# Will this change to a Trainium2 kernel pass its check?

The kernel runs 3 model parts in a row (gemma, jetmoe, whisper) on the 8 cores of one Trainium2 chip. It is written with Tile and Bass and kept as a source tree under src/, which a build step joins into one file. The check builds it, runs it in the instruction-level simulator with the race detector on, and compares the outputs with a reference. The source before the change passes.

## The change

~~~diff
--- a/src/jetmoe/plan.py
+++ b/src/jetmoe/plan.py
@@ -42,7 +42,7 @@
 DOWN_BANKS = ((0, 3), (3, 3), (6, 2), (8, 2), (10, 3), (13, 3))
 CUT_BANKS = ({DVE: 0, ACT: 1}, {DVE: 2, ACT: 3}, {DVE: 4}, {ACT: 5})
 TURN_BANKS = ((6, 7), (0, 1), (2, 3), (4, 5))
-SUM_BANKS = ({DVE: 2, ACT: 3}, {DVE: 6, ACT: 7}, {ACT: 0}, {ACT: 1})
-LATE_BANKS = (0, 1)
+SUM_BANKS = ({DVE: 2, ACT: 3}, {DVE: 6, ACT: 7}, {ACT: 6}, {ACT: 7})
+LATE_BANKS = (6, 7)
 LATE, KEPT = ("own", "small", "y_recv_last", "y_send_last"), ("near", "next", "own_last")
 
--- a/src/whisper/body.py
+++ b/src/whisper/body.py
@@ -24,7 +24,7 @@
     play(k, order, STAGES, background=k.bg)
 def first_residual(k):
     k.res1 = residual(k, k.xb, 4, 0, "x1")
-    o_projection(k, lambda: play_units(k, "K21 T30"), lambda: play_units(k, "T31"))
+    o_projection(k, lambda: play_units(k, "K40 T50"), lambda: play_units(k, "T51"))
 def second_residual(k):
     k.res2 = residual(k, k.x1f, 5, 2, "x2", more=6)
 def load_middle(k, n):
@@ -50,13 +50,14 @@
 def self_attention(k, finish):
     k.nc.scalar.preload_act_table_set("natural_log_exp_and_others")
     k.lnA, out = feature_columns(k, "tokens", k.rowsA, "lnA", "lnA", F32, NK)
+    play_units(k, "k_bias T00 T01 T10 K00 T11 K01 K10 K11 settle")
     ln1_normalize(k)
     out()
     next_loads(k)
-    keep_warm(k, 5, 4)
-    ln1_transpose(k)
     finish()
     keep_warm(k, 2, 4)
+    ln1_transpose(k)
+    keep_warm(k, 4, 4)
     constants(k)
     qkv_bias(k)
     out = residual_columns(k)
@@ -66,22 +67,21 @@
     more_constants(k)
     evacuate_qk(k)
     order = """
-        swap_c project:2 turn T00 T01 scores:0 scores:1 take_v k_bias K00a K01a warm:2:0 softmax:0 softmax:1
-        turn_p:0:1 warm:1:0 mix:0:1 gather_O K00b turn_c T10 scores:2 T11 softmax:2 K01b T20 turn_p:2 warm:1:4
-        mix:2 gather_C
+        swap_c project:2 turn T20 T21 scores:0 scores:1 take_v M0 softmax:0 softmax:1 K20 turn_p:0:1 warm:1:0 mix:0:1
+        gather_O T30 turn_c T31 scores:2 K21 softmax:2 K30 K31 turn_p:2 warm:1:4 mix:2 gather_C
     """
     play_units(k, order)
 def keys(k):
     k.vn = k.tile("w_out", "vn", [128, NF, 320])
     k.late = late_weights(k)
     order = """
-        row_tables late_constants K10 K11 T21 load_middle:0 M0 own K20 residual1 norms K30 load_middle:1
-        T40 K31 fold_cq
+        row_tables late_constants M2 load_middle:0 T40 T41 own residual1 norms load_middle:1 K41 fold_cq
     """
     play_units(k, order)
     k.bg.loads += k.late
+    k.bg.rate = 2
     order = """
-        T41 M2 spread_cq K40 swap_k:0:4 T50 T51 K41 cross_q K50- K51- M4- v_bias- swap_cq q_tiles settle swap_k:4:6
+        K50 spread_cq swap_k:0:4 K51 M4 cross_q v_bias- swap_cq q_tiles settle swap_k:4:6
     """
     play_units(k, order)
     k.kv_banks[:] = KV_BANKS[1]
--- a/src/whisper/loads.py
+++ b/src/whisper/loads.py
@@ -44,15 +44,15 @@
     mid = ins["w_o"][:, :].rearrange("(i r) c -> i r c", r=320)[:, 128:192].rearrange("i (s q) c -> i s (q c)", q=2)
     w_o = [Load([k.w_oO], [(k.w_oO[:, 0::2], wo[0:128]), (k.w_oO[:, 1::2], wo[192:320])])]
     w_o += [load(k.w_oC, mid, k.w_oC[:].rearrange("p q c -> p (q c)"))]
-    k.stream.section("ld_whisper", [*qkv, mem(0), *halves(k.w_ck, wck), mem(1)], in_flight=lambda i: 1)
-    k.next_loads = [*w_o, mem(2), mem(3)]
-    k.middle_loads = [[mem(4), mem(5)], halves(k.w_cv, wcv)]
+    k.stream.section("ld_whisper", [mem(0), *halves(k.w_ck, wck), mem(1), *qkv, mem(2)])
+    k.next_loads = [mem(3), *w_o, mem(4), mem(5)]
+    k.middle_loads = [[], halves(k.w_cv, wcv)]
 def next_loads(k):
     k.stream.section("ld_whisper2", k.next_loads, after=k.mark["x"], in_flight=lambda i: IN_FLIGHT)
 def late_weights(k):
     ins = k.ins
     k.w_cq = k.tile("w_cq", "w_cq", [P, NK, CW])
-    k.middle_loads[0].insert(1, load(k.w_cq, runs(ins["w_cq"][:, :])))
+    k.middle_loads[0].append(load(k.w_cq, runs(ins["w_cq"][:, :])))
     k.w_coO = k.tile("w_out", "w_coO", [P, N_CORES, CW])
     k.w_coC = k.tile("w_out", "w_coC", [64, 4, CW])
     wco = ins["w_co"][:, :].rearrange("(i r) c -> r i c", r=320)
~~~

## Review

The diff moves K, T and M units in src/whisper/body.py and calls play_units ahead of ln1_normalize, before constants and qkv_bias. Which functions in body.py surround those calls, and in what order do normalisation, transposes, loads and the o_projection stand?

~~~text
$ cat -n src/whisper/body.py | sed -n '1,80p'
1	from src.common.exchange import open_exchange
2	from src.common.hw import F32
3	from src.common.order import play
4	from src.common.products import keep_warm
5	from src.common.vectors import feature_columns
6	from src.whisper.columns import residual, residual_columns
7	from src.whisper.config import NF, NK
8	from src.whisper.cross_attn import (
9	    co_projection, cross_mix, cross_norm, cross_out, cross_scores, cross_softmax, cross_spread, cross_transpose,
10	    gather_cmix,
11	)
12	from src.whisper.cross_kv import kv_units, swap_k, swap_v
13	from src.whisper.cross_q import cross_q, cross_q_tiles, cross_qc_tile, fold_cq, spread_cq, swap_cq
14	from src.whisper.loads import first_loads, first_vectors, late_weights, next_loads, small_loads
15	from src.whisper.mlp import exchange_partials, final_residual, fold_up, gather_output, mlp, reduce_columns
16	from src.whisper.plan import KV_BANKS
17	from src.whisper.self_attn import (
18	    evacuate_qk, evacuate_v, gather_mixC, gather_mixO, ln1_normalize, ln1_transpose, o_projection, project_qkv,
19	    self_mix, self_mix_transpose, self_scores, self_softmax, self_transposes, self_transposes_c, swap_c,
20	)
21	from src.whisper.vectors import constants, late_constants, mask, more_constants, qkv_bias, row_tables
22	SENDS = 20
23	def play_units(k, order):
24	    play(k, order, STAGES, background=k.bg)
25	def first_residual(k):
26	    k.res1 = residual(k, k.xb, 4, 0, "x1")
27	    o_projection(k, lambda: play_units(k, "K21 T30"), lambda: play_units(k, "T31"))
28	def second_residual(k):
29	    k.res2 = residual(k, k.x1f, 5, 2, "x2", more=6)
30	def load_middle(k, n):
31	    k.stream.behind(k.middle_loads[n], k.bg.last)
32	def settle_units(k):
33	    k.bg.settle()
34	STAGES = dict(
35	    warm=keep_warm, more_constants=more_constants, row_tables=row_tables, late_constants=late_constants,
36	    swap_c=swap_c, project=project_qkv, take_v=evacuate_v, turn=self_transposes, turn_c=self_transposes_c,
37	    scores=self_scores, softmax=self_softmax, turn_p=self_mix_transpose, mix=self_mix, gather_O=gather_mixO,
38	    gather_C=gather_mixC, residual1=first_residual, residual2=second_residual, load_middle=load_middle,
39	    settle=settle_units, fold_cq=fold_cq, spread_cq=spread_cq, cross_q=cross_q, swap_cq=swap_cq, swap_k=swap_k,
40	    q_tiles=cross_q_tiles, qc_tile=cross_qc_tile, swap_v=swap_v, cross_scores=cross_scores,
41	    cross_softmax=cross_softmax, norm=cross_norm, turn_cross=cross_transpose, spread_norm=cross_spread,
42	)
43	def first_stages(k):
44	    first_vectors(k)
45	    small_loads(k)
46	def connect(k):
47	    received = k.received_tiles()
48	    k.ex = open_exchange(k, received, SENDS, 1, "b", patient=False)
49	    k.seen = [t for t in received if t is not k.OUT]
50	def self_attention(k, finish):
51	    k.nc.scalar.preload_act_table_set("natural_log_exp_and_others")
52	    k.lnA, out = feature_columns(k, "tokens", k.rowsA, "lnA", "lnA", F32, NK)
53	    ln1_normalize(k)
54	    out()
55	    next_loads(k)
56	    keep_warm(k, 5, 4)
57	    ln1_transpose(k)
58	    finish()
59	    keep_warm(k, 2, 4)
60	    constants(k)
61	    qkv_bias(k)
62	    out = residual_columns(k)
63	    project_qkv(k, 0)
64	    project_qkv(k, 1)
65	    out()
66	    more_constants(k)
67	    evacuate_qk(k)
68	    order = """
69	        swap_c project:2 turn T00 T01 scores:0 scores:1 take_v k_bias K00a K01a warm:2:0 softmax:0 softmax:1
70	        turn_p:0:1 warm:1:0 mix:0:1 gather_O K00b turn_c T10 scores:2 T11 softmax:2 K01b T20 turn_p:2 warm:1:4
71	        mix:2 gather_C
72	    """
73	    play_units(k, order)
74	def keys(k):
75	    k.vn = k.tile("w_out", "vn", [128, NF, 320])
76	    k.late = late_weights(k)
77	    order = """
78	        row_tables late_constants K10 K11 T21 load_middle:0 M0 own K20 residual1 norms K30 load_middle:1
79	        T40 K31 fold_cq
80	    """
~~~

body.py shows play_units going through STAGES with background k.bg, ln1_normalize before ln1_transpose, constants and qkv_bias after them; the changed call stands before all. Line 12 imports kv_units from src/whisper/cross_kv.py. What do the units K, T and M read, and on which banks?

~~~text
$ cat -n src/whisper/cross_kv.py | sed -n '1,80p'
1	from src.common.hw import ACT, ALU, BF16, DVE, F32, P, ts
2	from src.common.order import Background
3	from src.common.products import accumulate, combine, take, take_shifted, transpose_all
4	from src.common.vectors import feature_blocks
5	from src.whisper.config import HF, NF, NK
6	from src.whisper.plan import KV_BANKS
7	from src.whisper.vectors import vector_units
8	def frames(f):
9	    return slice(P * f, P * f + P)
10	def transposes(k, f, half):
11	    def unit():
12	        ps = k.psum("memT", [P, 5, P], BF16, half)
13	        mem = feature_blocks(k.mem[f][:], NK)[:, ts(half, 5), :]
14	        last = transpose_all(k.nc, k.c.ident[:], [(ps[:, a, :], mem[:, a, :]) for a in range(5)])
15	        dst = k.memT[:, 5 * half : 5 * half + 5, frames(f)]
16	        return last, lambda: take(k.nc, (DVE, ACT)[half], dst, ps[:])
17	    return unit
18	def k_heads(k, f, n, bank):
19	    cell = {}
20	    dst, bias = k.kn[:, HF * n + P * f : HF * n + P * f + P], k.b_ckf[:, n : n + 1]
21	    cols = slice(192 * n, 192 * n + 128)
22	    def multiply(half):
23	        pairs = [(k.w_ck[half][:, a, cols], k.memT[:, 5 * half + a, frames(f)]) for a in range(5)]
24	        return accumulate(k.nc, cell["ps"][:], pairs, start=half == 0, stop=half == 1)
25	    def first():
26	        cell["ps"] = k.psum(bank(), [P, P])
27	        return multiply(0), None
28	    def second():
29	        last, ps = multiply(1), cell["ps"]
30	        return last, lambda: take_shifted(k.nc, (DVE, ACT)[n], dst, ps[:], bias)
31	    def whole():
32	        first()
33	        return second()
34	    return first, second, whole
35	def k_middle(k, f, bank):
36	    def unit():
37	        ps = k.psum(bank(), [P, P])
38	        for a in range(NK):
39	            for b in range(2):
40	                k.nc.tensor.matmul(
41	                    ps[64 * b : 64 * b + 64, :], lhsT=k.w_ck[a // 5][:, a % 5, 128:192],
42	                    rhs=k.memT[:, a, frames(f + b)], start=a == 0, stop=a == NK - 1,
43	                )
44	        def out():
45	            for b in range(2):
46	                rows = slice(64 * b, 64 * b + 64)
47	                take_shifted(k.nc, ACT, k.kco[0:64, frames(f + b)], ps[rows, :], k.b_ckf[rows, 2:3])
48	        return None, out
49	    return unit
50	def v_frames(k, f, bank):
51	    cell = {}
52	    def multiply(half):
53	        pairs = [(k.memT[:, a, frames(f)], k.w_cv[a // 5][:, a % 5, :]) for a in range(5 * half, 5 * half + 5)]
54	        return accumulate(k.nc, cell["ps"][:], pairs, start=half == 0, stop=half == 1)
55	    def first():
56	        cell["ps"] = k.psum(bank(), [P, 320])
57	        return multiply(0), None
58	    def second():
59	        last, ps = multiply(1), cell["ps"]
60	        return last, lambda: combine(k.nc, k.vn[:, f, :], ps[:], k.b_cvb[:], ALU.add)
61	    return first, second
62	def kv_units(k):
63	    k.kco = k.tile("vectors", "kco", [P, HF])
64	    k.b_ckf = k.tile("vectors", "b_ckf", [P, 3], F32)
65	    k.kv_banks = list(KV_BANKS[0])
66	    def bank():
67	        k.kv_banks.append(k.kv_banks.pop(0))
68	        return k.kv_banks[-1]
69	    units = dict(zip(("k_bias", "norms", "own", "v_bias"), vector_units(k, bank)))
70	    for f in range(NF):
71	        v = v_frames(k, f, bank)
72	        for n in range(2):
73	            units[f"T{f}{n}"] = transposes(k, f, n)
74	            for part, unit in zip(("a", "b", ""), k_heads(k, f, n, bank)):
75	                units[f"K{f}{n}{part}"] = unit
76	            units[f"V{f}{n}"] = v[n]
77	        if f % 2 == 0:
78	            units[f"M{f}"] = k_middle(k, f, bank)
79	    return Background(k.stream, units, reads)
80	def reads(name):
~~~

cross_kv.py shows T units use a memT bank and k.c.ident, K units take the next bank of k.kv_banks and bias k.b_ckf, and kv_units returns Background imported from src/common/order.py on line 2. How does Background order and place units and their load waits, and what do settle, last and rate do?

~~~text
$ cat -n src/common/order.py | sed -n '1,80p'
1	def run(steps, count=None):
2	    while count is None or count > 0:
3	        try:
4	            next(steps)
5	        except StopIteration:
6	            return
7	        if count is not None:
8	            count -= 1
9	def play(k, order, stages, steps=(), background=None):
10	    for word in order.split():
11	        name, *args = word.rstrip("*-").split(":")
12	        if name in steps:
13	            run(steps[name], None if word.endswith("*") else 1)
14	        elif background is not None and name in background.units:
15	            background.unit(name, load=not word.endswith("-"))
16	        else:
17	            stages[name](k, *(int(arg) if arg.isdigit() else arg for arg in args))
18	class Background:
19	    def __init__(self, stream, units, reads):
20	        self.stream, self.units, self.reads = stream, units, reads
21	        self.evacuate, self.pending, self.last = None, None, None
22	        self.loads, self.rate = [], 1
23	    def unit(self, name, load=True):
24	        assert self.pending not in self.reads(name), (self.pending, name)
25	        last, evacuate = self.units.pop(name)()
26	        self.settle()
27	        self.evacuate, self.pending, self.last = evacuate, name, last or self.last
28	        if self.loads and load:
29	            self.stream.behind(self.loads[: self.rate], self.last)
30	            del self.loads[: self.rate]
31	    def settle(self):
32	        if self.evacuate:
33	            self.evacuate()
34	        self.evacuate, self.pending = None, None
~~~

order.py lines 23 to 34 show that evacuations lag by one unit and that line 24 asserts on a pending input; loads go behind last, up to rate. vector_units for k_bias, norms, own, v_bias comes from src/whisper/vectors.py by cross_kv.py line 7. What does k_bias read, and is it made by constants, qkv_bias or an earlier function?

~~~text
$ cat -n src/whisper/vectors.py | sed -n '1,80p'
1	import concourse.bass as bass
2	from src.common.constants import mask_later, where
3	from src.common.hw import ACT, ALU, AX, BF16, DVE, F32, P
4	from src.common.products import product, take
5	from src.common.vectors import feature_columns, spread
6	from src.whisper.config import CW, NA, NB, NK, T, TC
7	def mask(k):
8	    pool, k.mask = k.nc.gpsimd, k.tile("tokens", "mask", [T, T])
9	    pool.memset(k.mask[:], 0.0)
10	    mask_later(pool, k.mask[:])
11	def constants(k):
12	    nc = k.nc
13	    k.second = k.tile("tokens", "second", [1, 2])
14	    nc.vector.memset(k.second[:, 0:1], 0.0)
15	    nc.vector.memset(k.second[:, 1:2], 1.0)
16	    k.QA, k.QB, k.QC = (k.tile("tokens", n, [P, 120]) for n in ("QA", "QB", "QC"))
17	    for t in (k.QA, k.QB, k.QC):
18	        nc.vector.memset(t[:], 0.0)
19	def more_constants(k):
20	    k.every16 = k.tile("tokens", "every16", [P, 16])
21	    with k.nc.allow_low_precision("sums of one 1 and zeros"):
22	        k.nc.vector.tensor_reduce(
23	            out=k.every16[:], in_=k.c.ident[:].rearrange("p (r s) -> p s r", s=16), axis=AX, op=ALU.add
24	        )
25	def late_constants(k):
26	    for t in (k.kco, k.kcr):
27	        k.nc.gpsimd.memset(t[64:128, :], 0.0)
28	    k.mark["cleared"] = k.nc.gpsimd.memset(k.OUT[:], 0.0)
29	def row_tables(k):
30	    pool = k.nc.gpsimd
31	    k.sel = k.tile("tokens", "sel", [120, 2, P])
32	    k.tok = k.tile("tokens", "tok", [120, 2, T])
33	    k.tokC = k.tile("tokens", "tokC", [120, TC])
34	    pool.memset(k.sel[:], 1.0)
35	    pool.memset(k.tok[:], 0.0)
36	    pool.memset(k.tokC[:], 0.0)
37	    for j, n in enumerate((NA, NB)):
38	        where(pool, k.sel[:, j, 0:64], ALU.is_ge, 0.0, n - 1, -1, 0)
39	        where(pool, k.sel[:, j, 64:128], ALU.is_ge, 0.0, -n, 1, 0)
40	        cols = k.tok[:, j, 0:NA] if j == 0 else k.tok[:, j, NA:T]
41	        where(pool, cols, ALU.not_equal, 1.0, 0, 1, -1)
42	        where(pool, cols, ALU.not_equal, 1.0, -n, 1, -1)
43	    where(pool, k.tokC[:], ALU.not_equal, 1.0, -2 * NB, 1, -1)
44	def qkv_bias(k):
45	    ps = spread(k, k.b_qkv[:], "b_qkv", n=T)
46	    k.b_qkvb = k.tile("tokens", "b_qkv_bc", [T, 3, CW])
47	    take(k.nc, ACT, k.b_qkvb[:], ps[:])
48	def own_columns(k, m):
49	    return bass.ds(k.col0 + m, CW // 2, 2)
50	def vector_units(k, bank):
51	    nc, ident = k.nc, k.c.ident
52	    def k_bias():
53	        ps = k.psum(bank(), [P, 3])
54	        one = k.c.ones[0:1, 0:1]
55	        for n in range(2):
56	            product(nc, ps[:, n : n + 1], k.b_ck[:, 192 * n : 192 * n + 128], one)
57	        for lo in (0, 64):
58	            product(nc, ps[lo : lo + 64, 2:3], k.b_ck[:, 128:192], one)
59	        return None, lambda: take(nc, DVE, k.b_ckf[:], ps[:])
60	    def norms():
61	        k.lnB, out = feature_columns(k, "tokens", k.rowsB, "lnB", bank(), BF16, NK)
62	        return None, out
63	    def own():
64	        ps = k.psum(bank(), [80, 2, 7])
65	        for m in range(2):
66	            product(nc, ps[:, m, 0:4], k.rowsB[:, own_columns(k, m)], ident[:4, :4])
67	            product(nc, ps[:, m, 4:7], k.rowsO[:, m::2], ident[:3, :3])
68	        k.own = k.tile("tokens", "own", [80, 2, 7], F32)
69	        return None, lambda: take(nc, DVE, k.own[:], ps[:])
70	    def v_bias():
71	        ps = spread(k, k.b_cv[:], bank())
72	        k.b_cvb = k.tile("w_out", "b_cv_bc", [P, 320])
73	        return None, lambda: take(nc, ACT, k.b_cvb[:], ps[:])
74	    return k_bias, norms, own, v_bias
~~~

k_bias reads k.b_ck and k.c.ones through product and takes a bank() tile; none of these names is set by constants or qkv_bias on lines 11 to 47. Line 6 of cross_kv.py imports KV_BANKS from src/whisper/plan.py. Which banks do memT, K units, lnA and b_qkv use?

~~~text
$ cat -n src/whisper/plan.py | sed -n '1,80p'
1	from src.common.arena import SLOT, area
2	REGIONS = dict(
3	    frames=area("D3"),
4	    memT=area("H0"),
5	    w_cv=area("D2", SLOT, 6400),
6	    frames_last=area("D0", 4768, SLOT),
7	    w_v=area("D2", 0, 3840),
8	    more=area("D2", 3840, 4352),
9	    vectors=area("F", 0, 11264),
10	    w_cq=area("H2", 19520, 3200),
11	    w_out=area("H1"),
12	    w_down=area("C", 0, 12800),
13	    probs=area("D1"),
14	    far=area("F G", 13920, 10656),
15	    near=area("A B", 0, 5120),
16	    tokens=area("H2", 0, 19520),
17	    x1=area("C", 12800, 5184),
18	    x2=area("D0", 4768 + SLOT, 5472),
19	)
20	BANKS = dict(
21	    lnA=5, hT=7, hT_act=5, b_qkv=2, x_columns=3, qk=6, v=7, qkT=5, qkcT=7, scores=(6, 5, 7), pT=6, mix=5,
22	    x_new=(5, 6), gram=7,
23	    memT=(0, 1), cq_rows=0, cq_spread=5, cq=7, cqT=7, cqcT=5,
24	    cross_scores=(0, 3), cross_pT=(0, 1, 3, 4), norm=0, cross_mix=(2, 5),
25	    up_rows=4, up=(0, 1, 2, 3, 4), down=(7, 5, 0), token_row=6, x_rows=7, reduced=4,
26	)
27	KV_BANKS = ([2, 3, 4], [6, 7])
~~~

Whisper plan lines 20 to 27 put memT on banks 0 and 1, lnA on 5, K units on 2, 3, 4. Hazard A: own, vectors.py line 69, writes k.own in a lagged evacuation, and the diff removes K20 between own and residual1. Does residual, imported by body.py line 6, read k.own before its own units run?

~~~text
$ cat -n src/whisper/columns.py | sed -n '1,60p'
1	from src.common.hw import ALU, DVE, F32
2	from src.common.norms import rsqrt_by_exp, sum_of_parts, variance_of_sums
3	from src.common.products import combine, scaled_sum, take, take_scaled, take_shifted, turned
4	from src.whisper.config import D, EPS, T
5	from src.whisper.vectors import own_columns
6	def residual_columns(k):
7	    ps = turned(k, "x_columns", [k.x[:, own_columns(k, m)] for m in range(2)])
8	    k.xb = k.tile("tokens", "xb", [80, 2, T], F32)
9	    return lambda: take(k.nc, DVE, k.xb[:], ps[:])
10	def residual(k, res, bias, gain, name, more=None):
11	    nc, own = k.nc, lambda m, n: k.own[:, m, n : n + 1]
12	    scaled = k.tile(name, name + "_g", [80, 2, T], F32)
13	    for m in range(2):
14	        take_shifted(nc, DVE, res[:, m, :], res[:, m, :], own(m, bias))
15	        take_scaled(nc, DVE, scaled[:, m, :], res[:, m, :], own(m, gain))
16	    final = res
17	    if more is not None:
18	        final = k.tile(name, name + "_final", [80, 2, T], F32)
19	        for m in range(2):
20	            take_shifted(nc, DVE, final[:, m, :], res[:, m, :], own(m, more))
21	    return res, scaled, k.own[:, :, gain], final
22	def project_columns(k, tiles, split, res, name, X, ST, waiting, meanwhile):
23	    nc, tile = k.nc, k.tile
24	    full_res, scaled, gain, final_res = res
25	    yps = [k.psum("x_new", [80, T], turn=m) for m in range(2)]
26	    half = tile(name, name + "h", [80, 2, T])
27	    order = [(m, n) for m in range(2) for n in range(split)]
28	    order += [(m, n) for m in range(2) for n in range(split, len(tiles))]
29	    for m, n in order:
30	        if (m, n) == (0, split):
31	            waiting()
32	        w, act = tiles[n]
33	        nc.tensor.matmul(yps[m][:], lhsT=w[:, m::2], rhs=act, start=n == 0, stop=n == len(tiles) - 1)
34	    for m in range(2):
35	        scaled_sum(nc, half[:, m, :], yps[m][:], gain[:, m : m + 1], scaled[:, m, :])
36	    gather_x(k, half, X)
37	    raw = tile(name, name + "r", [80, 2, T])
38	    for m in range(2):
39	        combine(nc, raw[:, m, :], yps[m][:], full_res[:, m, :], ALU.add)
40	    meanwhile()
41	    gr = k.psum("gram", [T, T + 1])
42	    for m in range(2):
43	        fl = dict(stop=m == 1, skip_group_check=True)
44	        nc.tensor.matmul(gr[:, 0:T], lhsT=raw[:, m, :], rhs=raw[:, m, :], start=m == 0, **fl)
45	        nc.tensor.matmul(gr[:, T : T + 1], lhsT=raw[:, m, :], rhs=k.c.ones[0:80, 0:1], start=False, **fl)
46	    st, junk = tile(name, name + "_st", [T, 2], F32), tile(name, name + "_junk", [T, T], F32)
47	    scaled_sum(nc, junk[:], gr[:, 0:T], 1.0 / D, k.c.ident32[:T, :T], op=ALU.mult, accum_out=st[:, 1:2])
48	    take_scaled(nc, DVE, st[:, 0:1], gr[:, T : T + 1], -1.0 / D)
49	    k.ex.gather(ST[:], st[:])
50	    k.mark[name + "s"] = k.ex.last_trigger
51	    full = tile(name, name + "f", [80, 2, T], F32)
52	    for m in range(2):
53	        combine(nc, full[:, m, :], yps[m][:], final_res[:, m, :], ALU.add)
54	    return full
55	def gather_x(k, half, dst):
56	    k.ex.everyone(
57	        dst[:].rearrange("p (a m) t -> p a (m t)", m=2), half[:].rearrange("q m t -> q (m t)"),
58	        "R (s a) f -> S (R s) a f", sizes=dict(s=16, a=5),
59	    )
60	def token_sums(k, ST, name):
~~~

Hazard A is confirmed at columns.py lines 11 to 15: residual reads k.own on DVE as its first work, while order.py lines 26 to 34 emit the write to k.own with the following unit or a settle. Does the Tile library in lib/concourse refuse a tile read with no earlier write, or leave it to the simulator?

~~~text
$ grep -rnE '(uninit|unwritten|never written|before (it|any|being) w|not been written|no writer|without.*write|read.before.writ|not written)' lib/concourse
(library or docs, not printed)
~~~

lib/concourse/bass_interp_rust.pyi lines 453 to 465 declare a simulator check, on by default, that fails a read of bytes not last written through the tensor it reads; the lines showed no refusal by Tile. Hazard B, from the moved units in body.py: T and K now stand before finish and may wait on memory or banks that JetMoE holds. Where do src/jetmoe/plan.py regions and banks lie?

~~~text
$ cat -n src/jetmoe/plan.py | sed -n '1,60p'
1	from src.common.arena import SLOT, area
2	from src.common.hw import ACT, DVE
3	REGIONS = dict(
4	    gates=area("A", 4416, 160),
5	    small=area("H1", 0, 2 * SLOT),
6	    ws=area("D2", 4608, 11264),
7	    hT=area("D0", 4768 + SLOT, 5376),
8	    last=area("C", 2 * SLOT, 1056),
9	    more=area("H2", 4096, 640),
10	    xT=area("D1", 0, 16384),
11	    hsT=area("D1", 16384, 2048),
12	    s_send=area("D2", 2 * SLOT, 2048),
13	    hs_all=area("F", 0, 11264),
14	    next=area("F", 11264, 2560),
15	    s_recv=area("H2", 0, 4096),
16	    y_recv=area("A B", 0, 5120),
17	    y_recv_last=area("A B", 5120, 3072),
18	    near=area("E", 0, 8704),
19	    own=area("H2", 19520, 2560),
20	    own_last=area("H2", 22720, 1536),
21	    sg=area("H2", 4736, 14784),
22	    hid=area("D1", 0, 7392),
23	    yw=area("D1", 7392, 8192),
24	    y_send=area("F G", 13920, 5120),
25	    y_send_last=area("F G", 24576, 3072),
26	    slot0=area("H1", 2 * SLOT, SLOT),
27	    slot1=area("C", 0, SLOT),
28	    slot2=area("C", SLOT, SLOT),
29	    slot3=area("D0", 4768, SLOT),
30	    slot4=area("D3", 0, SLOT),
31	    slot5=area("D3", SLOT, SLOT),
32	    slot6=area("H0", 0, SLOT),
33	    slot7=area("H0", SLOT, SLOT),
34	    slot8=area("H0", 2 * SLOT, SLOT),
35	    slot9=area("D2", 0, SLOT),
36	    slot10=area("D2", SLOT, SLOT),
37	    slot11=area("E", 0, SLOT),
38	    dense=area("C"),
39	    dense_w=area("H1", 2 * SLOT, SLOT),
40	)
41	BANKS = dict(route=6, weigh=7)
42	DOWN_BANKS = ((0, 3), (3, 3), (6, 2), (8, 2), (10, 3), (13, 3))
43	CUT_BANKS = ({DVE: 0, ACT: 1}, {DVE: 2, ACT: 3}, {DVE: 4}, {ACT: 5})
44	TURN_BANKS = ((6, 7), (0, 1), (2, 3), (4, 5))
45	SUM_BANKS = ({DVE: 2, ACT: 3}, {DVE: 6, ACT: 7}, {ACT: 0}, {ACT: 1})
46	LATE_BANKS = (0, 1)
47	LATE, KEPT = ("own", "small", "y_recv_last", "y_send_last"), ("near", "next", "own_last")
~~~

JetMoE line 21 puts sg at H2 4736 to 19520, inside whisper's tokens region on line 16 of its plan, where k.own lies; LATE holds own, small, y_recv_last, y_send_last. memT covers H0, slots 6 to 8; frames covers slots 4 and 5. Where do mem, w_ck, qkv and w_cq lie in src/whisper/loads.py, and what order do the sections keep?

~~~text
$ cat -n src/whisper/loads.py | sed -n '1,78p'
1	from src.common.hw import N_CORES, P
2	from src.common.stream import Load, load, load_in_steps
3	from src.common.vectors import row, runs, tiles_of
4	from src.whisper.config import CW, D, HF, IN_FLIGHT, NK, NM, UP
5	def first_vectors(k):
6	    ins = k.ins
7	    k.rowsA = k.tile("vectors", "rowsA", [2, D])
8	    k.b_qkv = k.tile("vectors", "b_qkv", [1, 3, CW])
9	    k.b_ck = k.tile("vectors", "b_ck_row", [1, 320])
10	    pieces = [(k.rowsA[n : n + 1], row(ins[s][:])) for n, s in enumerate(("g_a", "b_a"))]
11	    pieces += [(k.b_qkv[:, n], row(ins["b_" + s][:])) for n, s in enumerate("qkv")]
12	    k.stream.aside(*pieces, (k.b_ck[:], row(ins["b_ck"][:])))
13	def small_loads(k):
14	    ins = k.ins
15	    k.rowsB = k.tile("vectors", "rowsB", [4, D])
16	    k.rowsO = k.tile("vectors", "rowsO", [3, CW])
17	    k.b_cv = k.tile("vectors", "b_cv_row", [1, 320])
18	    k.b_cq = k.tile("vectors", "b_cq_row", [1, CW])
19	    k.b_up = k.tile("vectors", "b_up_row", [1, UP])
20	    rows = [(k.rowsB[n : n + 1], row(ins[s][:])) for n, s in enumerate(("g_c", "b_c", "g_m", "b_m"))]
21	    loads = [Load([k.rowsB], rows)]
22	    rest = [(k.rowsO[n : n + 1], row(ins[s][:])) for n, s in enumerate(("b_o", "b_co", "b_down"))]
23	    rest += [(k.b_cv[:], row(ins["b_cv"][:])), (k.b_cq[:], row(ins["b_cq"][:])), (k.b_up[:], row(ins["b_up"][:]))]
24	    k.stream.section("small", [*loads, Load([k.rowsO, k.b_cv, k.b_cq, k.b_up], rest)])
25	def first_loads(k):
26	    ins, tile = k.ins, k.tile
27	    k.w_qkv = [tile(region, "w_" + n, [P, NK, CW]) for n, region in (("q", "memT"), ("k", "memT"), ("v", "w_v"))]
28	    k.w_oC = tile("w_v", "w_oC", [P, 2, CW])
29	    k.mem = [tile("frames", f"mem{f}", [P, D]) for f in range(3)]
30	    k.w_ck = [tile("frames", f"w_ck{n}", [P, 5, 320]) for n in range(2)]
31	    k.kn = tile("frames", "kn", [P, 2 * HF])
32	    k.memT = tile("memT", "memT", [P, NK, HF])
33	    k.w_cv = [tile("w_cv", f"w_cv{n}", [P, 5, 320]) for n in range(2)]
34	    k.mem += [tile("memT", "mem3", [P, D])] + [tile("frames_last", f"mem{f}", [P, D]) for f in (4, 5)]
35	    k.w_oO = tile("frames_last", "w_oO", [P, N_CORES, CW])
36	    memr = tiles_of(ins["mem"][:, :])
37	    wck, wcv = runs(ins["w_ck"][:, :]), runs(ins["w_cv"][:, :])
38	    wo = ins["w_o"][:, :].rearrange("(i r) c -> r i c", r=320)
39	    def mem(f):
40	        return load(k.mem[f], memr[:, f])
41	    def halves(tiles, src):
42	        return [load(t, src[:, 5 * n : 5 * n + 5]) for n, t in enumerate(tiles)]
43	    qkv = [load(w, runs(ins["w_" + s][:, :])) for w, s in zip(k.w_qkv, "qkv")]
44	    mid = ins["w_o"][:, :].rearrange("(i r) c -> i r c", r=320)[:, 128:192].rearrange("i (s q) c -> i s (q c)", q=2)
45	    w_o = [Load([k.w_oO], [(k.w_oO[:, 0::2], wo[0:128]), (k.w_oO[:, 1::2], wo[192:320])])]
46	    w_o += [load(k.w_oC, mid, k.w_oC[:].rearrange("p q c -> p (q c)"))]
47	    k.stream.section("ld_whisper", [*qkv, mem(0), *halves(k.w_ck, wck), mem(1)], in_flight=lambda i: 1)
48	    k.next_loads = [*w_o, mem(2), mem(3)]
49	    k.middle_loads = [[mem(4), mem(5)], halves(k.w_cv, wcv)]
50	def next_loads(k):
51	    k.stream.section("ld_whisper2", k.next_loads, after=k.mark["x"], in_flight=lambda i: IN_FLIGHT)
52	def late_weights(k):
53	    ins = k.ins
54	    k.w_cq = k.tile("w_cq", "w_cq", [P, NK, CW])
55	    k.middle_loads[0].insert(1, load(k.w_cq, runs(ins["w_cq"][:, :])))
56	    k.w_coO = k.tile("w_out", "w_coO", [P, N_CORES, CW])
57	    k.w_coC = k.tile("w_out", "w_coC", [64, 4, CW])
58	    wco = ins["w_co"][:, :].rearrange("(i r) c -> r i c", r=320)
59	    k.w_up = k.tile("w_out", "w_up_sb", [P, NK, UP])
60	    k.w_down = k.tile("w_down", "w_down_sb", [P, NM, D])
61	    wd = runs(ins["w_down"][:, :])
62	    co = [(k.w_coO[:, 0::2], wco[0:128]), (k.w_coO[:, 1::2], wco[192:320]), (k.w_coC[:], wco[128:192])]
63	    up = load_in_steps(k.w_up, runs(ins["w_up"][:, :]), 1)
64	    halves = [(m, slice(lo, lo + 640)) for m in range(NM) for lo in (0, 640)]
65	    down = [(k.w_down[:, m, at], wd[:, m, at]) for m, at in halves]
66	    return [Load([], [piece]) for piece in [*co, *up.pieces, *down]]
~~~

loads.py lines 29 to 35 put mem0 to mem2, w_ck and kn in frames, memT and mem3 in H0; line 51 waits for k.mark["x"]. Hazard C: JetMoE's changed banks or finish may hold something a moved unit needs. Where are SUM_BANKS, LATE_BANKS, finish, mark x and self_attention used, and what defines section and its in_flight default?

~~~text
$ grep -rnE '(SUM_BANKS|LATE_BANKS|LATE\b|KEPT|finish|mark\["x"\]|self_attention|first_loads|connect\(|kv_units|def section|def behind|def tile\b|def psum|in_flight|release\()' src
src/jetmoe/body.py:6:from src.jetmoe.combine import collect, finish_sums, hand_on, send_rows, start_sums
src/jetmoe/body.py:16:from src.jetmoe.plan import LATE
src/jetmoe/body.py:53:def connect(k, following):
src/jetmoe/body.py:121:    k.finished_tiles()
src/jetmoe/body.py:124:    k.ex_root = open_exchange(k, k.finished, len(BATCHES), 0, "c")
src/jetmoe/body.py:128:        finish_batch(k, i)
src/jetmoe/body.py:134:    k.ex_root.meet(*k.finished)
src/jetmoe/body.py:138:def finish_batch(k, i):
src/jetmoe/body.py:141:        finish_sums(k, g)
src/jetmoe/body.py:142:def finish_last(k):
src/jetmoe/body.py:143:    finish_batch(k, LAST)
src/jetmoe/body.py:145:    k.free(*LATE)
src/jetmoe/layer.py:39:    def finished_tiles(self):
src/jetmoe/layer.py:48:        self.finished = [*self.near, *(far[:, :] for far in self.far if far is not None)]
src/jetmoe/overflow.py:53:    def tile(name, shape, dtype=BF16, region="dense"):
src/jetmoe/plan.py:45:SUM_BANKS = ({DVE: 2, ACT: 3}, {DVE: 6, ACT: 7}, {ACT: 0}, {ACT: 1})
src/jetmoe/plan.py:46:LATE_BANKS = (0, 1)
src/jetmoe/plan.py:47:LATE, KEPT = ("own", "small", "y_recv_last", "y_send_last"), ("near", "next", "own_last")
src/jetmoe/routed.py:35:    def finish_shared():
src/jetmoe/routed.py:38:    Projection(k, p, 0).run(order, {(0, cuts[1]): finish_shared, (0, cuts[2]): lambda: wait(p.tile3, 4)})
src/jetmoe/combine.py:6:from src.jetmoe.plan import SUM_BANKS
src/jetmoe/combine.py:10:    width, (_, at) = GROUPS[g][1] * P // len(SUM_BANKS[g]), in_batch(g)
src/jetmoe/combine.py:11:    for n, (which, b) in enumerate(SUM_BANKS[g].items()):
src/jetmoe/combine.py:22:def finish_sums(k, g):
src/whisper/body.py:12:from src.whisper.cross_kv import kv_units, swap_k, swap_v
src/whisper/body.py:14:from src.whisper.loads import first_loads, first_vectors, late_weights, next_loads, small_loads
src/whisper/body.py:46:def connect(k):
src/whisper/body.py:50:def self_attention(k, finish):
src/whisper/body.py:58:    finish()
src/whisper/body.py:123:def token_path(k, finish, collect, stores):
src/whisper/body.py:124:    first_loads(k)
src/whisper/body.py:125:    k.bg = kv_units(k)
src/whisper/body.py:128:    connect(k)
src/whisper/body.py:129:    self_attention(k, finish)
src/whisper/cross_kv.py:62:def kv_units(k):
src/whisper/self_attn.py:16:    k.mark["x"] = mean_and_variance(k.nc, k.x, mv[:], st[:], cuts)
src/whisper/loads.py:25:def first_loads(k):
src/whisper/loads.py:47:    k.stream.section("ld_whisper", [*qkv, mem(0), *halves(k.w_ck, wck), mem(1)], in_flight=lambda i: 1)
src/whisper/loads.py:51:    k.stream.section("ld_whisper2", k.next_loads, after=k.mark["x"], in_flight=lambda i: IN_FLIGHT)
src/schedule.py:13:from src.jetmoe.plan import KEPT, LATE, LATE_BANKS
(59 lines in all)
~~~

LATE_BANKS is imported in src/schedule.py line 13; finish_last, jetmoe/body.py lines 142 to 145, frees LATE after finishing sums; mark x is set in self_attn.py line 16; the default in_flight did not show within the 40 printed lines. Around the use in schedule.py, who holds LATE_BANKS and regions, which finish does token_path receive, and could moved units wait on them?

~~~text
$ cat -n src/schedule.py | sed -n '1,75p'
1	from src.common.hw import N_BANKS, P, POOL
2	from src.common.order import run
3	from src.gemma import body as gemma_body
4	from src.gemma.config import NT
5	from src.gemma.down import keep_own, store as store_rows
6	from src.gemma.layer import Gemma
7	from src.jetmoe import body as jetmoe_body
8	from src.jetmoe.combine import collect, store as store_moe
9	from src.jetmoe.config import AHEAD, D as MOE_WIDTH, LAST, TB
10	from src.jetmoe.dispatch import spare_columns
11	from src.jetmoe.layer import Jetmoe
12	from src.jetmoe.loads import load_gates, load_shared, load_shared_down
13	from src.jetmoe.plan import KEPT, LATE, LATE_BANKS
14	from src.jetmoe.route import route
15	from src.whisper import body as whisper_body
16	from src.whisper.config import D as TEXT_WIDTH, T as TEXT_TOKENS
17	from src.whisper.layer import Whisper
18	def schedule(program):
19	    with program.tc.manual_schedule():
20	        gemma = Gemma(program, program.outs[0])
21	        gemma_body.prologue(gemma)
22	        gemma_body.attention(gemma)
23	        moe = Jetmoe(program, program.outs[1], gemma.own_rows)
24	        gemma_body.projection_and_norm(gemma)
25	        gemma_body.first_units(gemma)
26	        load_gates(moe)
27	        load_shared(moe)
28	        feed(moe, range(4, 9))
29	        routing = route(moe)
30	        gemma_body.other_units(gemma, beside_units(moe, routing))
31	        gemma_body.output(gemma, beside_output(gemma, moe, routing))
32	        jetmoe_body.last_tile(moe)
33	        store_rows(gemma, NT - 1)
34	        gemma.ex_out.settle()
35	        gemma.free("late", "rows", "sums", "pair", "parts", "x1_own")
36	        jetmoe_body.connect(moe, [P, TEXT_WIDTH])
37	        jetmoe_body.shared_expert(moe)
38	        moe.free("ws")
39	        feed(moe, (9, 10), [i for i in range(9, len(moe.ring.pieces)) if i != 11])
40	        gemma.free("next")
41	        moe.routed_tiles()
42	        keep_own(gemma)
43	    jetmoe_body.routed_expert(moe)
44	    text = Whisper(program, program.outs[2], moe.following[0:TEXT_TOKENS, :])
45	    with program.tc.manual_schedule():
46	        jetmoe_body.down_and_sums(moe, lambda: whisper_body.first_stages(text))
47	        gemma.map.close()
48	        moe.map.let_go(*(bank for bank in range(N_BANKS) if bank not in LATE_BANKS))
49	        moe.free(*(region for region in moe.map.regions if region not in (*LATE, *KEPT)))
50	        whisper_body.token_path(
51	            text, lambda: jetmoe_body.finish_last(moe), lambda: collect(moe, (LAST,)),
52	            (lambda: store_moe(moe, AHEAD), lambda: store_moe(moe, (LAST,))),
53	        )
54	def feed(moe, slots, pieces=None, after=None):
55	    moe.slots(*slots)
56	    moe.ring.feed(f"ring{slots[0]}", pieces or slots, after)
57	def beside_units(moe, routing):
58	    def between(n):
59	        if n == NT:
60	            moe.program.rank(POOL)
61	        elif n == 2 * NT:
62	            feed(moe, (0,))
63	            load_shared_down(moe)
64	        elif n > 2 * NT:
65	            run(routing, 1)
66	    return between
67	def beside_output(gemma, moe, routing):
68	    def between(t):
69	        if t == 0:
70	            feed(moe, (1, 2))
71	            run(routing, 1)
72	        elif t == 1:
73	            run(routing)
74	        elif t == 2:
75	            store_rows(gemma, 0)
~~~

schedule.py lines 48 to 51 release every bank outside LATE_BANKS and every region outside LATE and KEPT before token_path, with finish_last as finish. For hazard A, do the docs say how Tile or the simulator answers a tile read ahead of its first write?

~~~text
$ grep -rnE '([Uu]ninit|[Uu]nwritten|another tensor|never written|no (one|thing|writer)|first write|(read|reads|reading) .{0,40}(before|without) .{0,30}writ|not (yet )?(been )?written)' docs
(library or docs, not printed)
~~~

The printed docs lines did not say how Tile answers a read ahead of a tile's first write. The simulator stub's check, where left on as by default, raises on unwritten or foreign bytes. The units' lag in order.py and the read in columns.py decide hazard A. Still open are the default in_flight of the ld_whisper section, the rate of 2 for late loads and Tile's own answer. Does the changed kernel stop on the read of k.own?

## Verdict

1. The change plays K and T units before ln1_normalize, reorders loads, sets bg.rate to 2, moves JetMoE's late banks to 6 and 7, and turns "own K20 residual1" into "own residual1".
2. A unit's evacuation is emitted only by the next unit or settle (order.py lines 26 to 34). The own unit allocates k.own at once and returns the DVE take that writes it (vectors.py lines 68 and 69).
3. Before, K20 stood between them, so the take was emitted before residual1.
4. Now first_residual (body.py lines 25 to 27) calls residual first; columns.py lines 14 and 15 read k.own on DVE. The take comes only with K40, played inside o_projection afterwards. The assertion in order.py line 24 covers units alone, and residual1 is a stage, so it does not catch this.
5. k.own lies in tokens, H2 0 to 19520, over JetMoE's old sg. The read precedes the first write, and the simulator by default checks for unwritten or foreign bytes. A bad read weighs most.
6. Banks: lnA holds 5, the early units use 0 to 4, JetMoE keeps 6 and 7 until finish, and schedule.py lines 48 and 49 release the rest; no bank or region wait on finish was found.
7. Open: the default in_flight of ld_whisper, where the late loads land at rate 2, and whether Tile itself refuses the early read. These weigh less.

Forecast: bad read.

## The check

~~~text
tile_stack_gemma_jetmoe_whisper_b.py: 50 modules, 3210 lines
E   concourse.bass_interp.WorkerFailure: Worker process crashed during simulation: 1 (exit code 1), 2 (exit code 1), 3 (exit code 1), 5 (exit code 1), 6 (exit code 1)
E   Worker 1 raised RuntimeError: Attempt to read data for sbuf tensor whisper_own_9154 (id: 352) accessed memory that's potentially conflicting with
E     - jetmoe_sg_4796 (debug: Some(OpDebugInfo(OpDebugInfoData { op_name: None, tensorizer_id: None, filename: Some("tile_stack_gemma_jetmoe_whisper_b.py"), lineno: Some(69), bass_funcname: Some("common_arena__Arena.place"), kernel_name: Some("test_tile_stack_gemma_jetmoe_whisper_b:timed_kernel"), 
E    [len(self.mem_ids) = 394]
E   caused by RuntimeError: in instruction I-9157: OpDebugInfo(OpDebugInfoData { op_name: None, tensorizer_id: None, filename: Some("tile_stack_gemma_jetmoe_whisper_b.py"), lineno: Some(571), bass_funcname: Some("common_products__take_shifted"), kernel_name: Some("test_tile_stack_gemma_jetmoe_whisper_b:timed_kernel"), 
E   (The other workers' errors are in this exception's `raised`, and on stderr.)
1 failed
~~~

## Finding the cause

The run answered yes: a take_shifted read of whisper_own found bytes last written as jetmoe_sg, which fits residual reading k.own ahead of its take. The candidate cure emits that take before residual1. Where in src/whisper do the other readers of k.own, bg.rate, bg.loads and settle stand?

~~~text
$ grep -rnE '(k\.own\b|bg\.|settle|\brate\b)' src/whisper
src/whisper/body.py:31:    k.stream.behind(k.middle_loads[n], k.bg.last)
src/whisper/body.py:32:def settle_units(k):
src/whisper/body.py:33:    k.bg.settle()
src/whisper/body.py:39:    settle=settle_units, fold_cq=fold_cq, spread_cq=spread_cq, cross_q=cross_q, swap_cq=swap_cq, swap_k=swap_k,
src/whisper/body.py:53:    play_units(k, "k_bias T00 T01 T10 K00 T11 K01 K10 K11 settle")
src/whisper/body.py:81:    k.bg.loads += k.late
src/whisper/body.py:82:    k.bg.rate = 2
src/whisper/body.py:84:        K50 spread_cq swap_k:0:4 K51 M4 cross_q v_bias- swap_cq q_tiles settle swap_k:4:6
src/whisper/body.py:90:    k.bg.rate = 2
src/whisper/body.py:92:        V00 V01 V10 V11 settle swap_v:0:2 cross_scores:0 qc_tile cross_softmax:0
src/whisper/body.py:93:        V20 V21 settle swap_v:2:3 cross_scores:1 cross_softmax:1
src/whisper/body.py:98:        V30 V31 settle swap_v:3:4 V40- V41- settle swap_v:4:5 norm:0 V50- V51- settle swap_v:5:6
src/whisper/body.py:112:    k.stream.behind(k.bg.loads, k.mark["x2s"])
src/whisper/body.py:119:    k.ex.settle()
src/whisper/vectors.py:68:        k.own = k.tile("tokens", "own", [80, 2, 7], F32)
src/whisper/vectors.py:69:        return None, lambda: take(nc, DVE, k.own[:], ps[:])
src/whisper/columns.py:11:    nc, own = k.nc, lambda m, n: k.own[:, m, n : n + 1]
src/whisper/columns.py:21:    return res, scaled, k.own[:, :, gain], final
~~~

The changed order strings in body.py decide which unit emits the take of k.own and what is pending at K40, by the assertion in order.py line 24. With the change applied, what are the exact lines in keys that hold own, residual1 and the units around them, and where does the raised rate apply?

~~~text
$ cat -n src/whisper/body.py | sed -n '72,138p'
72	    """
73	    play_units(k, order)
74	def keys(k):
75	    k.vn = k.tile("w_out", "vn", [128, NF, 320])
76	    k.late = late_weights(k)
77	    order = """
78	        row_tables late_constants M2 load_middle:0 T40 T41 own residual1 norms load_middle:1 K41 fold_cq
79	    """
80	    play_units(k, order)
81	    k.bg.loads += k.late
82	    k.bg.rate = 2
83	    order = """
84	        K50 spread_cq swap_k:0:4 K51 M4 cross_q v_bias- swap_cq q_tiles settle swap_k:4:6
85	    """
86	    play_units(k, order)
87	    k.kv_banks[:] = KV_BANKS[1]
88	    second_residual(k)
89	def values(k):
90	    k.bg.rate = 2
91	    order = """
92	        V00 V01 V10 V11 settle swap_v:0:2 cross_scores:0 qc_tile cross_softmax:0
93	        V20 V21 settle swap_v:2:3 cross_scores:1 cross_softmax:1
94	    """
95	    play_units(k, order)
96	    k.nc.scalar.preload_act_table_set("gelu_apprx_tanh_and_others")
97	    order = """
98	        V30 V31 settle swap_v:3:4 V40- V41- settle swap_v:4:5 norm:0 V50- V51- settle swap_v:5:6
99	        turn_cross:0:0 turn_cross:1:0 turn_cross:0:1 turn_cross:1:1 warm:1:6
100	    """
101	    play_units(k, order)
102	    cross_mix(k, [(g, f) for g in range(2) for f in range(4)] + [(0, 4), (1, 4)])
103	    play_units(k, "norm:1 spread_norm warm:1:6")
104	    cross_mix(k, [(0, 5), (1, 5)], last=True)
105	    cross_out(k)
106	    gather_cmix(k)
107	def mlp_and_output(k, collect, stores):
108	    keep_warm(k, 6, 6)
109	    fold_up(k, (0, 1, 2))
110	    co_projection(k, lambda: keep_warm(k, 2, 3))
111	    fold_up(k, (3, 4))
112	    k.stream.behind(k.bg.loads, k.mark["x2s"])
113	    stores[0]()
114	    final_residual(k)
115	    keep_warm(k, 4, 6)
116	    mlp(k, collect)
117	    stores[1]()
118	    exchange_partials(k)
119	    k.ex.settle()
120	    keep_warm(k, 6, 5)
121	    reduce_columns(k)
122	    gather_output(k, k.seen)
123	def token_path(k, finish, collect, stores):
124	    first_loads(k)
125	    k.bg = kv_units(k)
126	    k.registers()
127	    mask(k)
128	    connect(k)
129	    self_attention(k, finish)
130	    keys(k)
131	    values(k)
132	    mlp_and_output(k, collect, stores)
~~~

cross_kv.py line 79 hands the function reads of line 80 to Background, and order.py line 24 asserts that the pending unit is in none of those reads. Which units does reads name for K and M, so that moving a T unit behind own instead of settling would trip the assertion at K40?

~~~text
$ cat -n src/whisper/cross_kv.py | sed -n '78,115p'
78	            units[f"M{f}"] = k_middle(k, f, bank)
79	    return Background(k.stream, units, reads)
80	def reads(name):
81	    return {f"T{name[1]}{half}" for half in range(2)} if name[0] in "KMV" else set()
82	def swap_k(k, lo, hi):
83	    at = slice(P * lo, P * hi)
84	    def moves(parity):
85	        other = (1 - parity) * HF
86	        return [(1, [(k.kx[:, at], k.kn[:, other + P * lo : other + P * hi]), (k.kcr[0:64, at], k.kco[0:64, at])])]
87	    k.ex.pair(moves)
88	def swap_v(k, lo, hi):
89	    tiles = range(lo, hi)
90	    def moves(parity):
91	        own, other = (0, 192) if parity == 0 else (192, 0)
92	        to_sibling = [(k.vr[:, f, 0:128], k.vn[:, f, other : other + 128]) for f in tiles]
93	        to_sibling += [(k.vr[:, f, 128:192], k.vn[:, f, 128:192]) for f in tiles]
94	        return [(1, to_sibling), (0, [(k.vo[:, f, :], k.vn[:, f, own : own + 128]) for f in tiles])]
95	    k.ex.pair(moves)
~~~

Nothing in src/whisper outside vectors.py line 68 creates k.own, columns.py lines 11 and 21 read it, and cross_kv.py line 81 forbids a pending T4 unit at K40. Swapping T41 behind own would trip that assertion. Does a settle between own and residual1 in body.py line 78 let the check pass?

The message names a take_shifted read of whisper_own over bytes of jetmoe_sg. The unit own (vectors.py lines 63 to 69) creates k.own in H2 and returns the DVE take that fills it; order.py lines 25 to 27 keep that take until the next unit or a settle. The change's order in body.py line 78 puts residual1, a stage, directly after own where K20 used to stand. first_residual calls residual, whose columns.py lines 14 and 15 read k.own on DVE, before o_projection plays K40 and so emits the take. The bytes still hold sg, placed by jetmoe/plan.py line 21 inside whisper's tokens region. A settle after own emits the take first and leaves the moved units, loads and banks as the change set them.

~~~diff
--- a/src/whisper/body.py
+++ b/src/whisper/body.py
@@ -75,7 +75,7 @@
     k.vn = k.tile("w_out", "vn", [128, NF, 320])
     k.late = late_weights(k)
     order = """
-        row_tables late_constants M2 load_middle:0 T40 T41 own residual1 norms load_middle:1 K41 fold_cq
+        row_tables late_constants M2 load_middle:0 T40 T41 own settle residual1 norms load_middle:1 K41 fold_cq
     """
     play_units(k, order)
     k.bg.loads += k.late
~~~

The check likely passes: the take of k.own is emitted on DVE before residual reads it, and K40 then starts with nothing pending. The default in_flight of ld_whisper and the late loads at rate 2 were not read through, so a later failure there remains possible.

~~~text
tile_stack_gemma_jetmoe_whisper_b.py: 50 modules, 3210 lines
Relative error of output 0 in the simulator: 8.000e-03
Relative error of output 1 in the simulator: 9.049e-03
Relative error of output 2 in the simulator: 1.021e-02
1 passed
~~~

## Why

In src/whisper/vectors.py the unit own creates k.own and returns the DVE take that fills it; Background in src/common/order.py holds that take until the next unit or a settle. The change to src/whisper/body.py removed K20 from between own and residual1, so residual in src/whisper/columns.py read k.own through take_shifted before K40, inside o_projection, could emit the take. The run stopped on a read of whisper_own potentially conflicting with jetmoe_sg. With one settle added after own and the rest of the change kept, the check passed, which isolates the late take as the cause.

In these orders, residual1 directly after own failed, and the check passed where something that emits the pending take stood between them: K20 in the source before the change, settle in the version that passed.

Read before the verdict: src/whisper/body.py:1-80, src/whisper/cross_kv.py:1-80, src/common/order.py:1-80, src/whisper/vectors.py:1-80, src/whisper/plan.py:1-80, src/whisper/columns.py:1-60, src/jetmoe/plan.py:1-60, src/whisper/loads.py:1-78, src/schedule.py:1-75.
